# Will this change to a Trainium2 kernel pass its check?

The kernel runs 3 model parts in a row (persimmon, moonl, qwen317) on the 8 cores of one Trainium2 chip. It is written with Tile and Bass and kept as a source tree under src/, which a build step joins into one file. The check builds it, runs it in the instruction-level simulator with the race detector on, and compares the outputs with a reference. The source before the change passes.

## The change

~~~diff
--- a/src/common/attend.py
+++ b/src/common/attend.py
@@ -23,7 +23,7 @@
     def __init__(self, job, view):
         m = job.mem
         self.job, self.view = job, view
-        self.score_banks = Ring([m.banks[0:2], m.banks[2:4]])
+        self.score_pairs, self.score_banks = Ring([m.banks[0:2], m.banks[2:4]]), m.ring(*view.score_banks)
         self.flip_banks, self.mix_bank = m.ring(4, 5), m.banks[6]
         self.out_banks, self.late_banks = m.ring(7), m.ring(7, 0, 1, 2, 3)
         self.third_banks = m.ring(3)
@@ -59,8 +59,9 @@
             yield self.output(self.late_banks)
     def scores(self, u):
         job, pe = self.job, self.job.pe
-        banks = self.score_banks.next()
-        u.pair, u.banks = banks[0].pair, banks if u.keys > 512 else banks[:1]
+        u.banks = self.score_pairs.next() if u.keys > 512 else [self.score_banks.next()]
+        u.pair = u.banks[0].pair
+        u.s = u.pair[:, : u.keys] if u.keys > 512 else u.banks[0].f32[:, : u.keys]
         job.touch(u.pair, job.mem.table16, *self.view.operands[0])
         hold(pe, *(b.free for b in u.banks), *self.view.score_marks(u.tile))
         for start in range(0, u.keys, 512):
@@ -68,14 +69,14 @@
             terms = self.view.score_terms(u.head, u.tile, slice(start, stop))
             for j, (q, k) in enumerate(terms):
                 ends = stop < u.keys and j == len(terms) - 1
-                pe.matmul(u.pair[:, start:stop], q, k, start=j == 0, stop=ends)
-        u.scored = job.P.tick(pe.matmul(u.pair[:, u.keys - 128 : u.keys], job.ident, job.causal, start=False, stop=True))
+                pe.matmul(u.s[:, start:stop], q, k, start=j == 0, stop=ends)
+        u.scored = job.P.tick(pe.matmul(u.s[:, u.keys - 128 : u.keys], job.ident, job.causal, start=False, stop=True))
     def soften(self, u):
         job = self.job
         u.probs, room = self.probs.next(), self.rooms.next()
         top, u.total = room[:, 0:1], room[:, 1:2]
         job.touch(u.pair, self.room, u.probs.t)
-        u.p, s = u.probs.t[:, : u.keys], u.pair[:, : u.keys]
+        u.p, s = u.probs.t[:, : u.keys], u.s
         hold(job.dve, u.scored)
         maxed = job.V.tick(job.dve.tensor_reduce(top, s, AX.X, Op.max, negate=True))
         hold(job.act, maxed, u.probs.free)
--- a/src/moonl/attention.py
+++ b/src/moonl/attention.py
@@ -5,6 +5,7 @@
 class View:
     prefix, heads, chunks, chunks_a_step = "m_", HEADS, 3, 3
     dve_copies = maximum_last = True
+    score_banks = 0, 1, 2
     def __init__(self, job, marks):
         self.job, self.mem, self.marks = job, job.mem, marks
         m = job.mem
--- a/src/persimmon/attention.py
+++ b/src/persimmon/attention.py
@@ -3,6 +3,7 @@
 class View:
     prefix, heads, chunks, chunks_a_step = "p_", HEADS, 4, 1
     dve_copies = False
+    score_banks = 0, 2
     maximum_last = False
     def __init__(self, job):
         self.job, self.mem = job, job.mem
--- a/src/persimmon/middle.py
+++ b/src/persimmon/middle.py
@@ -8,7 +8,7 @@
 def blocks_of(ap, n):
     return ap[:, : BLOCKS * n].rearrange("p (k r) -> p k r", k=BLOCKS)
 def sum_columns(job, group, banks):
-    m, act, dve, tiles = job.mem, job.act, job.dve, GROUPS[group]
+    m, act, tiles = job.mem, job.act, GROUPS[group]
     half, first, width = tiles[0] // 3, RUN * (tiles[0] % 3), RUN * len(tiles) * BLOCKS
     rows, received, res = getattr(m, f"rows{half}"), [getattr(m, f"recv{t}") for t in tiles], getattr(m, f"resP{group}")
     job.touch(rows, res, m.sumsP)
@@ -20,22 +20,25 @@
     hold(act, full)
     for i, bank in enumerate(banks):
         cut = slice(share * i, share * i + share)
-        copied = job.A.tick(act.activation(m.sumsP[:, cut], bank.f32[:, :share], Act.Copy))
-    hold(dve, copied)
-    for i, bank in enumerate(banks):
-        bank.free = job.V.tick(dve.tensor_copy(flat[:, share * i : share * i + share], bank.f32[:, :share]))
-    return copied, bank.free
-def center(job, group, summed, bank):
-    m, act, dve, n, (copied, kept) = job.mem, job.act, job.dve, RUN * len(GROUPS[group]), summed
-    res, sums, centered = getattr(m, f"resP{group}"), blocks_of(m.sumsP, n), blocks_of(m.centeredP, n)
-    job.touch(res, m.sumsP, m.centeredP, m.squaresP, m.scaledP, m.vec_cols, bank.pair)
-    full = totals(job, lambda k: sums[:, k, :], BLOCKS, n, bank, copied)
-    hold(dve, full, kept)
-    mean = over_blocks(bank.f32[:, :n], BLOCKS)
-    bank.free = job.V.tick(dve.scalar_tensor_tensor(centered, mean, -1.0 / WIDTH, res[:], Op.mult, Op.add))
-    hold(act, bank.free)
+        act.activation(m.sumsP[:, cut], bank.f32[:, :share], Act.Copy)
+        bank.free = job.A.tick(act.activation(flat[:, cut], bank.f32[:, :share], Act.Copy))
+    return bank.free
+def mean(job, group, copied, bank):
+    m, n = job.mem, RUN * len(GROUPS[group])
+    sums = blocks_of(m.sumsP, n)
+    job.touch(m.sumsP, m.meansP)
+    hold(job.act, totals(job, lambda k: sums[:, k, :], BLOCKS, n, bank, copied))
+    bank.free = job.A.tick(job.act.activation(m.meansP[:, :n], bank.f32[:, :n], Act.Copy, scale=-1.0 / WIDTH))
+    return bank.free
+def center(job, group, totalled):
+    m, act, dve, n = job.mem, job.act, job.dve, RUN * len(GROUPS[group])
+    res, centered = getattr(m, f"resP{group}"), blocks_of(m.centeredP, n)
+    job.touch(res, m.centeredP, m.squaresP, m.scaledP, m.meansP, m.vec_cols)
+    hold(dve, totalled)
+    last = job.V.tick(dve.tensor_tensor(centered, res[:], over_blocks(m.meansP[:, :n], BLOCKS), Op.add))
+    hold(act, last)
     squared = job.A.tick(act.activation(m.squaresP[:, : BLOCKS * n], m.centeredP[:, : BLOCKS * n], Act.Square))
-    hold(dve, bank.free)
+    hold(dve, last)
     gain = over_rows(all_columns(job, "persimmon_g_m", BLOCKS), n)
     return squared, job.V.tick(dve.tensor_tensor(blocks_of(m.scaledP, n), centered, gain, Op.mult))
 def root(job, group, centered, bank):
--- a/src/persimmon/plan.py
+++ b/src/persimmon/plan.py
@@ -55,6 +55,7 @@
     for name, dtype, at in (("sums", BF16, 162816), ("squares", BF16, 164352), ("centered", F32, 165888), ("scaled", F32, 168960)):
         put(f"{name}P", (128, 768), dtype, at, (1, 4))
     put("rootsP", (128, 48), F32, 172032, (1, 4))
+    put("meansP", (128, 48), F32, 172224, (1, 4))
     for i in range(2):
         put(f"relu{i}", (128, 384), F32, 151552 + 1536 * i, (3, 4))
     attend.place(mem, "p_", 173056, (1, 2))
--- a/src/persimmon/program.py
+++ b/src/persimmon/program.py
@@ -57,12 +57,13 @@
         with job.section():
             summed = middle.sum_columns(job, group, [m.banks[5]])
             advance(steps, 1)
-            centered = middle.center(job, group, summed, m.banks[4])
+            totalled = middle.mean(job, group, summed, m.banks[4])
             advance(steps, 1)
-            rooted = middle.root(job, group, centered, m.banks[5])
+            centered = middle.center(job, group, totalled)
             advance(steps, 1)
+            rooted = middle.root(job, group, centered, m.banks[4])
+            rows = tile(t)
             normed = middle.norm(job, group, rooted)
-            rows = tile(t)
         x.scatter(received[t][:], rows[:])
         x.gather(getattr(m, f"gathered{group}")[:], normed[:])
     with job.section():
@@ -74,7 +75,7 @@
         up.blocks(0, range(0, 4))
         summed = middle.sum_columns(job, 2, m.banks[6:8])
         up.blocks(0, range(4, 5))
-        centered = middle.center(job, 2, summed, m.banks[4])
+        centered = middle.center(job, 2, middle.mean(job, 2, summed, m.banks[4]))
         up.blocks(0, range(5, 6))
         normed = middle.norm(job, 2, middle.root(job, 2, centered, m.banks[5]))
     x.gather(m.gathered2[:, :, :8], normed[:, :8])
~~~

## Review

The change alters score banks in attend.py, the Persimmon middle functions and adds meansP at byte 172224. What does the first part of the present src/common/attend.py hold?

~~~text
$ cat -n src/common/attend.py | sed -n '1,80p'
1	from concourse import mybir
2	from src.common.arena import BF16, F32
3	from src.common.order import Ring, Slot, hold
4	Op, Act = mybir.AluOpType, mybir.ActivationFunctionType
5	AX = mybir.AxisListType
6	def place(mem, prefix, at, phases):
7	    for i in range(2):
8	        mem.place(f"{prefix}probs{i}", (128, 768), BF16, at + 1536 * i, phases)
9	        mem.place(f"{prefix}probsT{i}", (128, 768), BF16, at + 3072 + 1536 * i, phases)
10	        mem.place(f"{prefix}mixT{i}", (128, 256), BF16, at + 6144 + 512 * i, phases)
11	    mem.place(f"{prefix}soft_room", (128, 8), F32, at + 7168, phases)
12	def advance(steps, n):
13	    for _ in range(n):
14	        assert next(steps) is None
15	def finish(steps):
16	    while (done := next(steps)) is None:
17	        pass
18	    return done
19	class Unit:
20	    def __init__(self, tile, head):
21	        self.tile, self.head, self.keys = tile, head, 128 * (tile + 1)
22	class Attention:
23	    def __init__(self, job, view):
24	        m = job.mem
25	        self.job, self.view = job, view
26	        self.score_banks = Ring([m.banks[0:2], m.banks[2:4]])
27	        self.flip_banks, self.mix_bank = m.ring(4, 5), m.banks[6]
28	        self.out_banks, self.late_banks = m.ring(7), m.ring(7, 0, 1, 2, 3)
29	        self.third_banks = m.ring(3)
30	        pair = lambda name: Ring([Slot(getattr(m, f"{view.prefix}{name}{i}")) for i in range(2)])
31	        self.probs, self.flips, self.mixes = pair("probs"), pair("probsT"), pair("mixT")
32	        self.room = getattr(m, f"{view.prefix}soft_room")
33	        self.rooms = Ring([self.room[:, 2 * i : 2 * i + 2] for i in range(4)])
34	        self.chunks, self.copies = [], []
35	    def tiles(self, tiles, send):
36	        units = [Unit(t, h) for t in tiles for h in range(self.view.heads)]
37	        n = len(units)
38	        last = self.view.maximum_last
39	        for i in range(-2, n + 1):
40	            if i + 2 < n:
41	                self.scores(units[i + 2])
42	            if 0 <= i + 1 < n and not last:
43	                self.soften(units[i + 1])
44	            done = [self.output(self.out_banks)] if len(self.chunks) > 1 and self.view.chunks_a_step > 1 else []
45	            if 0 <= i < n:
46	                self.flip(units[i])
47	            if i >= 1:
48	                self.mix(units[i - 1])
49	            if 0 <= i + 1 < n and last:
50	                self.soften(units[i + 1])
51	            if self.chunks:
52	                done.append(self.output(self.out_banks))
53	            if self.chunks and self.view.chunks_a_step > 2:
54	                done.append(self.output(self.third_banks if i > 3 else self.out_banks))
55	            if i >= 1 and units[i - 1].head == self.view.heads - 1:
56	                self.collect(units[i - 1], send())
57	            yield done[-1] if done else None
58	        while self.chunks:
59	            yield self.output(self.late_banks)
60	    def scores(self, u):
61	        job, pe = self.job, self.job.pe
62	        banks = self.score_banks.next()
63	        u.pair, u.banks = banks[0].pair, banks if u.keys > 512 else banks[:1]
64	        job.touch(u.pair, job.mem.table16, *self.view.operands[0])
65	        hold(pe, *(b.free for b in u.banks), *self.view.score_marks(u.tile))
66	        for start in range(0, u.keys, 512):
67	            stop = min(start + 512, u.keys)
68	            terms = self.view.score_terms(u.head, u.tile, slice(start, stop))
69	            for j, (q, k) in enumerate(terms):
70	                ends = stop < u.keys and j == len(terms) - 1
71	                pe.matmul(u.pair[:, start:stop], q, k, start=j == 0, stop=ends)
72	        u.scored = job.P.tick(pe.matmul(u.pair[:, u.keys - 128 : u.keys], job.ident, job.causal, start=False, stop=True))
73	    def soften(self, u):
74	        job = self.job
75	        u.probs, room = self.probs.next(), self.rooms.next()
76	        top, u.total = room[:, 0:1], room[:, 1:2]
77	        job.touch(u.pair, self.room, u.probs.t)
78	        u.p, s = u.probs.t[:, : u.keys], u.pair[:, : u.keys]
79	        hold(job.dve, u.scored)
80	        maxed = job.V.tick(job.dve.tensor_reduce(top, s, AX.X, Op.max, negate=True))
~~~

The lines showed the score banks as two pairs (line 26), late_banks over banks 7, 0, 1, 2, 3 (line 28) and third_banks over bank 3 (line 29). The change lets Moonlight score into banks 0, 1, 2. What do the remaining lines of attend.py free, and with which tick?

~~~text
$ cat -n src/common/attend.py | sed -n '80,159p'
80	        maxed = job.V.tick(job.dve.tensor_reduce(top, s, AX.X, Op.max, negate=True))
81	        hold(job.act, maxed, u.probs.free)
82	        u.exped = job.A.tick(job.act.activation(u.p, s, Act.Exp, bias=top, accum_out=u.total))
83	        for bank in u.banks:
84	            bank.free = u.exped
85	    def flip(self, u):
86	        job, dve, pe = self.job, self.job.dve, self.job.pe
87	        hold(dve, u.exped)
88	        inverted = job.V.tick(dve.reciprocal(u.total, u.total))
89	        hold(dve, inverted)
90	        ready = job.V.tick(dve.tensor_scalar(u.p, u.p, u.total, None, Op.mult))
91	        u.bank = self.flip_banks.next()
92	        job.touch(u.bank.pair, self.room, u.probs.t, job.mem.table16)
93	        hold(pe, ready, u.bank.free)
94	        for k in range(u.tile + 1):
95	            cut = slice(128 * k, 128 * k + 128)
96	            last = pe.transpose(u.bank.b16[:, cut], u.p[:, cut], job.ident)
97	        u.probs.free = u.turned = job.P.tick(last)
98	    def mix(self, u):
99	        job, pe, view = self.job, self.job.pe, self.view
100	        u.flips = self.flips.next()
101	        job.touch(u.flips.t, self.mix_bank.pair, u.bank.pair, *view.operands[1])
102	        hold(job.dve, u.turned, u.flips.free)
103	        u.bank.free = job.V.tick(job.dve.tensor_copy(u.flips.t[:, : u.keys], u.bank.b16[:, : u.keys]))
104	        hold(pe, u.bank.free, *view.value_marks(u.tile))
105	        if u.head == 0:
106	            hold(pe, self.mix_bank.free)
107	        rows, cols = view.mix_place(u.head)
108	        for k in range(u.tile + 1):
109	            flipped = u.flips.t[:, 128 * k : 128 * k + 128]
110	            last = pe.matmul(self.mix_bank.f32[rows, cols], view.values(u.head, k), flipped, start=k == 0, stop=k == u.tile)
111	        u.flips.free = u.mixed = job.P.tick(last)
112	    def collect(self, u, out):
113	        job, slot = self.job, self.mixes.next()
114	        job.touch(slot.t, self.mix_bank.pair)
115	        hold(job.act, u.mixed, slot.free)
116	        self.mix_bank.free = job.A.tick(job.act.activation(slot.t[:], self.mix_bank.f32[:, :256], Act.Copy))
117	        self.chunks = [(u.tile, slot, self.mix_bank.free, out, n) for n in range(self.view.chunks)]
118	    def output(self, banks):
119	        job, pe, view = self.job, self.job.pe, self.view
120	        tile, slot, mixed, out, n = self.chunks.pop(0)
121	        bank, cut = banks.next(), slice(512 * n, 512 * n + 512)
122	        job.touch(bank.pair, slot.t, out, *view.operands[2])
123	        hold(pe, mixed, bank.free, *view.out_marks)
124	        for k in range(2):
125	            last = pe.matmul(bank.f32, slot.t[:, 128 * k : 128 * k + 128], view.out_weights(k, cut), start=k == 0, stop=k == 1)
126	        slot.free = self.read = job.P.tick(last)
127	        if (banks is self.late_banks or view.dve_copies) and n % 2:
128	            hold(job.dve, slot.free)
129	            bank.free = job.V.tick(job.dve.tensor_copy(out[:, cut], bank.f32))
130	        else:
131	            hold(job.act, slot.free)
132	            bank.free = job.A.tick(job.act.activation(out[:, cut], bank.f32, Act.Copy))
133	        self.copies.append(bank.free)
134	        if n == view.chunks - 1:
135	            copies, self.copies = self.copies, []
136	            return tile, out, copies
~~~

Lines 82 to 84, inside soften, free a unit's score banks, and line 41 scores a unit before the previous one is softened. Open hazards: a pair and a single bank meeting, bank sharing with banks passed to sum_columns, mean and root, and meansP at 172224. Where are the heads, order and tiles calls written?

~~~text
$ grep -rnE 'HEADS\b|\.tiles\(|ORDER|GROUPS =|advance\(|attention\.begin|Attention\(' src
src/handover.py:3:from src.moonl.config import ORDER
src/handover.py:65:    steps = attention.begin(job, projection.marks).tiles(ORDER, job.send_rows)
src/handover.py:68:        advance(steps, 2)
src/handover.py:75:        advance(steps, 2)
src/moonl/config.py:2:HEADS, PLAIN, TURNED, VALUE = 2, 128, 64, 128
src/moonl/config.py:6:ORDER = (0, 1, 4, 3, 2)
src/moonl/config.py:7:GROUPS = ((0, 1), (4,), (3, 2))
src/moonl/project.py:4:from src.moonl.config import BLOCKS, HALVES, HEADS, LATENT_BLOCKS, PLAIN, SCALE, TILES, TURNED
src/moonl/project.py:27:    for h in range(HEADS):
src/moonl/project.py:62:        for h in range(HEADS):
src/moonl/project.py:78:        for h in range(HEADS):
src/moonl/project.py:105:        for h in range(HEADS):
src/moonl/project.py:111:        values = m.wlift[:].rearrange("p k (h e) -> p k h e", h=HEADS)
src/moonl/attention.py:4:from src.moonl.config import HEADS, VALUE
src/moonl/attention.py:6:    prefix, heads, chunks, chunks_a_step = "m_", HEADS, 3, 3
src/moonl/attention.py:36:    return Attention(job, View(job, marks))
src/moonl/program.py:3:from src.moonl.config import ORDER, WIDTH
src/moonl/program.py:12:    for t in ORDER[:3]:
src/moonl/program.py:17:        advance(steps, 1)
src/moonl/program.py:20:    scatter(ORDER[3], rows)
src/moonl/program.py:26:    scatter(ORDER[4], rows)
src/common/attend.py:12:def advance(steps, n):
src/persimmon/config.py:2:HEADS, HEAD, TURN = 4, 64, 16
src/persimmon/config.py:3:COLS = HEADS * HEAD
src/persimmon/config.py:6:GROUPS = ((0, 1), (2,), (3, 4, 5))
src/persimmon/attention.py:2:from src.persimmon.config import HEAD, HEADS
src/persimmon/attention.py:4:    prefix, heads, chunks, chunks_a_step = "p_", HEADS, 4, 1
src/persimmon/attention.py:25:    return Attention(job, View(job))
src/persimmon/program.py:18:        steps = attention.begin(job).tiles(range(6), job.send_rows)
src/persimmon/program.py:19:        advance(steps, 2)
src/persimmon/program.py:59:            advance(steps, 1)
src/persimmon/program.py:61:            advance(steps, 1)
src/persimmon/program.py:63:            advance(steps, 1)
~~~

The list showed Moonlight starting tiles with ORDER at handover.py 65, and HEADS 2 at moonl/config.py 2. What does src/persimmon/program.py set as tile order, groups and banks around the changed section?

~~~text
$ cat -n src/persimmon/program.py | sed -n '1,80p'
1	from src.common.attend import advance, finish
2	from src.common.warm import keep
3	from src.persimmon import attention, middle, mlp, tail
4	from src.persimmon.opening import Opening
5	def opening(job, vectors):
6	    m, x, waiting = job.mem, job.exchange, []
7	    def step():
8	        done = next(steps)
9	        if done:
10	            job.result([done[1]], done[2])
11	            waiting.append(done[:2])
12	    with x.block([m.first1[:]], sends=1):
13	        with job.section():
14	            first = Opening(job)
15	        x.gather(m.first1[:], m.firstT1[:])
16	    with job.section():
17	        first.projections(vectors)
18	        steps = attention.begin(job).tiles(range(6), job.send_rows)
19	        advance(steps, 2)
20	        for t in (3, 4, 5):
21	            for i in range(4):
22	                first.quarter(t, i)
23	                step()
24	                if i == 0:
25	                    first.flip(t - 2, 7)
26	                    first.measure(t - 1)
27	                if i == 1:
28	                    first.finish(t - 1)
29	            first.begin(t)
30	        step()
31	        keep(job, job.mem.banks[5], 3)
32	        first.flip(4, 7)
33	        first.measure(5)
34	        step()
35	        keep(job, job.mem.banks[4], 3)
36	        step()
37	        keep(job, job.mem.banks[5], 3)
38	        first.finish(5)
39	        step()
40	        keep(job, job.mem.banks[4], 3)
41	        first.flip(5, 7)
42	        first.close()
43	    return first.own, steps, waiting
44	def attention_and_up(job, own, steps, waiting, begun, raised):
45	    m, x, job.own_marks = job.mem, job.exchange, own
46	    received = m.numbered("recv", range(6))
47	    def tile(t):
48	        _, rows, copies = finish(steps)
49	        job.result([rows], copies)
50	        return rows
51	    for t, rows in waiting:
52	        x.scatter(received[t][:], rows[:])
53	    with job.section():
54	        rows = tile(2)
55	    x.scatter(received[2][:], rows[:])
56	    for group, t in ((0, 3), (1, 4)):
57	        with job.section():
58	            summed = middle.sum_columns(job, group, [m.banks[5]])
59	            advance(steps, 1)
60	            centered = middle.center(job, group, summed, m.banks[4])
61	            advance(steps, 1)
62	            rooted = middle.root(job, group, centered, m.banks[5])
63	            advance(steps, 1)
64	            normed = middle.norm(job, group, rooted)
65	            rows = tile(t)
66	        x.scatter(received[t][:], rows[:])
67	        x.gather(getattr(m, f"gathered{group}")[:], normed[:])
68	    with job.section():
69	        rows = tile(5)
70	    x.scatter(received[5][:], rows[:])
71	    assert next(steps, None) is None
72	    up = mlp.Up(job)
73	    with job.section():
74	        up.blocks(0, range(0, 4))
75	        summed = middle.sum_columns(job, 2, m.banks[6:8])
76	        up.blocks(0, range(4, 5))
77	        centered = middle.center(job, 2, summed, m.banks[4])
78	        up.blocks(0, range(5, 6))
79	        normed = middle.norm(job, 2, middle.root(job, 2, centered, m.banks[5]))
80	    x.gather(m.gathered2[:, :, :8], normed[:, :8])
~~~

ORDER is (0, 1, 4, 3, 2) with two heads, so Moonlight's unit 3 takes bank 0 of the ring 0, 1, 2 and unit 4 takes the pair 0:2, scored before unit 3 is softened. Persimmon takes tiles 0 to 5 with four heads. Do ring slots share the Bank objects of m.banks, and what bytes do pair and f32 cover?

~~~text
$ cat -n src/common/arena.py | sed -n '1,80p'
1	from concourse import mybir
2	from src.common.order import Ring
3	F32, BF16 = mybir.dt.float32, mybir.dt.bfloat16
4	SIZE = {F32: 4, BF16: 2}
5	BASE = 16512
6	BYTES = 212736
7	class Bank:
8	    def __init__(self, pair, half):
9	        self.pair = pair
10	        self.f32 = pair[:, 512 * half : 512 * half + 512]
11	        self.b16 = self.f32.bitcast(BF16)
12	        self.free = None
13	class Arena:
14	    def __init__(self, nc):
15	        self.nc, self.placed, self.mem = nc, [], {}
16	        self.slab = nc.alloc_sbuf_tensor("slab", [128, BYTES], mybir.dt.uint8)
17	        self.pairs = [nc.alloc_psum_tensor(f"pair{i}", [128, 1024], F32) for i in range(4)]
18	        self.banks = [Bank(self.pairs[i // 2], i % 2) for i in range(8)]
19	    def place(self, name, shape, dtype, at, phases):
20	        size = SIZE[dtype]
21	        for n in shape[1:]:
22	            size *= n
23	        assert at % 32 == 0 and at + size <= BYTES, (name, at, size)
24	        for other, lo, hi, first, last in self.placed:
25	            apart = at >= hi or lo >= at + size or phases[0] > last or first > phases[1]
26	            assert apart, f"{name} at {at}+{size} meets {other} at {lo}..{hi}"
27	        self.placed.append((name, at, at + size, *phases))
28	        self.mem[name] = self.nc.alloc_sbuf_tensor_at(name, list(shape), dtype, offset=BASE + at)
29	        return self.mem[name]
30	    def __getattr__(self, name):
31	        return self.__dict__["mem"][name]
32	    def numbered(self, name, numbers):
33	        return [self.mem[f"{name}{i}"] for i in numbers]
34	    def ring(self, *numbers):
35	        return Ring(self.banks[i] for i in numbers)
~~~

Arena ring slots are the objects of m.banks (line 35), pair covers both halves of one 1024-column tensor, and place asserts that live byte ranges stay apart (lines 24 to 26). The assertion decides meansP: what are the placements around line 55 of src/persimmon/plan.py, including tiles placed by a loop whose end is computed?

~~~text
$ cat -n src/persimmon/plan.py | sed -n '1,70p'
1	import concourse.bass as bass
2	from src.common import attend
3	from src.common.arena import BF16, F32
4	EIGHT = ("core_a", "core_b", "hbm")
5	SHARDS = {
6	    **{f"persimmon_w_{n}": (None, EIGHT) for n in ("q", "k", "v", "up")},
7	    **{f"persimmon_b_{n}": (EIGHT,) for n in ("q", "k", "v", "up")},
8	    **{f"persimmon_w_{n}": (EIGHT, None) for n in ("o", "down")},
9	}
10	VECTORS = [f"persimmon_{n}" for n in ("g_m", "b_m", "b_up", "b_down")]
11	def place(mem):
12	    put = mem.place
13	    for t in range(3):
14	        put(f"input{t}", (128, 2048), BF16, 4096 * t, (0, 0))
15	    put("first1", (128, 8, 16, 48), BF16, 12288, (0, 0))
16	    put("gathered0", (128, 8, 16, 32), BF16, 24576, (1, 4))
17	    put("gathered1", (128, 8, 16, 16), BF16, 32768, (1, 4))
18	    put("gathered2", (128, 8, 16, 48), BF16, 36864, (1, 4))
19	    put("hT", (128, 16, 768), BF16, 24576, (0, 0))
20	    for i in range(6):
21	        put(f"recv{i}", (128, 2048), BF16, 4096 * i, (1, 11))
22	    put("wqkv", (128, 3, 16, 256), BF16, 49152, (0, 0))
23	    put("wup", (128, 16, 1024), BF16, 73728, (0, 4))
24	    put("wdn0", (128, 2, 2048), BF16, 106496, (3, 6))
25	    put("wdn1", (128, 6, 2048), BF16, 114688, (0, 6))
26	    put("qz", (128, 4, 768), BF16, 106496, (0, 2))
27	    put("wo", (128, 2, 2048), BF16, 139264, (0, 2))
28	    put("kT", (128, 2, 768), BF16, 147456, (1, 2))
29	    put("v", (128, 6, 256), BF16, 153600, (0, 2))
30	    put("hidT", (128, 8, 6, 128), BF16, 139264, (3, 6))
31	    for i in range(2):
32	        put(f"qk{i}", (128, 8, 64), F32, 156672 + 2048 * i, (0, 0))
33	        put(f"turned{i}", (128, 8, 64), F32, 160768 + 2048 * i, (0, 0))
34	        put(f"squares{i}", (128, 8, 64), F32, 164864 + 2048 * i, (0, 0))
35	        put(f"crossed{i}", (128, 8, 32), F32, 168960 + 1024 * i, (0, 0))
36	        put(f"qkr{i}", (128, 512), BF16, 171008 + 1024 * i, (0, 0))
37	        put(f"qk_sums{i}", (128, 16), F32, 180288 + 64 * i, (0, 1))
38	    put("turn_a", (128, 6, 2, 64), F32, 206432, (0.5, 0.5))
39	    put("turn_b", (128, 6, 2, 32), F32, 193536, (0.5, 0.5))
40	    put("angles", (128, 2, 6, 16), BF16, 177792, (0, 0))
41	    put("head_gain", (128, 2, 64), F32, 183744, (0, 0))
42	    put("small_rows", (1, 896), BF16, 184256, (0, 0))
43	    put("norm_cols16", (128, 2, 16), BF16, 179968, (0, 0))
44	    put("norm_cols", (128, 2, 16), F32, 180032, (0, 0))
45	    put("qkv_bias", (128, 768), BF16, 190976, (0.5, 0.5))
46	    put("room_b", (128, 32), F32, 180416, (0, 0))
47	    put("first_room", (128, 11, 48), F32, 186304, (0, 0))
48	    put("normed1", (48, 2048), BF16, 173056, (0, 0))
49	    put("table32", (128, 608), F32, 181248, (0, 0))
50	    put("vec_rows", (128, 128), BF16, 186048, (0, 0))
51	    for g, (n, at) in enumerate(((32, 156672), (16, 158720), (48, 159744))):
52	        put(f"resP{g}", (128, 16, n), F32, at, (1, 7))
53	    for half, at in enumerate((162816, 171008)):
54	        put(f"yP{half}", (128, 16, 48), BF16, at, (5, 9))
55	    for name, dtype, at in (("sums", BF16, 162816), ("squares", BF16, 164352), ("centered", F32, 165888), ("scaled", F32, 168960)):
56	        put(f"{name}P", (128, 768), dtype, at, (1, 4))
57	    put("rootsP", (128, 48), F32, 172032, (1, 4))
58	    for i in range(2):
59	        put(f"relu{i}", (128, 384), F32, 151552 + 1536 * i, (3, 4))
60	    attend.place(mem, "p_", 173056, (1, 2))
61	    for i in range(3):
62	        put(f"send{i}", (128, 2048), BF16, 181248 + 4096 * i, (1, 10))
63	    put("firstT1", (128, 16, 48), BF16, 195072, (0, 0))
64	    put("flipped0", (128, 16, 32), BF16, 193536, (1, 4))
65	    put("flipped1", (128, 16, 16), BF16, 194560, (1, 4))
66	    put("flipped2", (128, 16, 48), BF16, 195072, (1, 4))
67	    put("rows0", (49, 2048), BF16, 196608, (0, 9))
68	    put("rows1", (49, 2048), BF16, 200704, (0, 9))
69	    for t in range(6):
70	        put(f"page{t}", (128, 2048), BF16, 106496 + 4096 * t if t < 4 else 139264 + 4096 * (t - 4), (7, 7))
~~~

In src/persimmon/plan.py the range 172224 to 172416 meets qkr1 (phase 0) and yP1 (phases 5 to 9), neither within phases 1 to 4, and nothing else there by those lines. Separately, which marks does Moonlight's score_marks return for tile 4, and could one of them order unit 4 behind unit 3's soften?

~~~text
$ cat -n src/moonl/attention.py | sed -n '1,40p'
1	from concourse import mybir
2	from src.common.attend import Attention
3	from src.common.order import hold
4	from src.moonl.config import HEADS, VALUE
5	class View:
6	    prefix, heads, chunks, chunks_a_step = "m_", HEADS, 3, 3
7	    dve_copies = maximum_last = True
8	    def __init__(self, job, marks):
9	        self.job, self.mem, self.marks = job, job.mem, marks
10	        m = job.mem
11	        self.operands = [m.qnT, m.knT, m.qrz, m.krT], [m.v2], [m.wo2]
12	        self.out_marks = (job.wo2_ready,)
13	    def score_marks(self, tile):
14	        upto = slice(0, tile + 1)
15	        return [self.marks["qn"][tile], self.marks["qr"][tile], self.job.qr_cleared, *self.marks["kn"][upto], *self.marks["kr"][upto]]
16	    def score_terms(self, head, tile, keys):
17	        m = self.mem
18	        flat = lambda t: t.rearrange("p t i -> p (t i)")
19	        plain = (m.qnT[:, head, tile, :], flat(m.knT[:, head])[:, keys])
20	        return [plain, (m.qrz[:, head, tile, :], flat(m.krT[:])[:, keys])]
21	    def value_marks(self, tile):
22	        return self.marks["v"][: tile + 1]
23	    def values(self, head, block):
24	        return self.mem.v2[:, block, VALUE * head : VALUE * head + VALUE]
25	    def mix_place(self, head):
26	        return slice(0, 128), slice(128 * head, 128 * head + 128)
27	    def out_weights(self, block, cut):
28	        return self.mem.wo2[:, block, cut]
29	def silence_copy(job):
30	    m = job.mem
31	    job.touch(m.wo2, m.core_flags)
32	    hold(job.pool, job.wo2_mark, job.flag_mark)
33	    rows = m.wo2[:, 0, :]
34	    job.wo2_ready = job.G.tick(job.pool.tensor_scalar(rows, rows, m.core_flags[:, 0:1], None, mybir.AluOpType.mult))
35	def begin(job, marks):
36	    return Attention(job, View(job, marks))
~~~

The place in which Moonlight's steps are advanced decides what stands between units 3 and 4. Which instructions and sections stand around each advance in src/handover.py?

~~~text
$ cat -n src/handover.py | sed -n '55,105p'
55	        asked = projection.queries(0)
56	        job.result([m.tokens0], [asked])
57	        lat = enter.flip_latent(job, 1, ready, m.banks[7])
58	    x.gather(m.latent1[:], lat[:])
59	    return projection
60	def down_and_entry(job):
61	    m, x, banks, pages = job.mem, job.exchange, job.mem.ring(0, 1, 2, 3), tail.pages(job)
62	    job.xT_marks, job.normed_mark, job.latn_read = [None, None], None, None
63	    job.kcache_marks = [None] * 4
64	    projection = second_half(job, banks, *first_half(job, banks))
65	    steps = attention.begin(job, projection.marks).tiles(ORDER, job.send_rows)
66	    with job.section():
67	        projection.keys_values(0)
68	        advance(steps, 2)
69	        last = tail.columns_out(job, (5,), m.banks[4])
70	        tail.rows_out(job, 0, job.xT_marks[0], [m.banks[5], m.banks[7]])
71	        job.rows1_marks = tail.rows_out(job, 1, last, [m.banks[6], m.banks[4]])
72	    for i in (0, 2, 4):
73	        x.to_first(pages[i : i + 2], i)
74	    with job.section():
75	        advance(steps, 2)
76	        projection.banks, projection.swap_banks = m.ring(0, 1, 7), m.ring(4)
77	        projection.arrange(1)
78	        asked = projection.queries(1)
79	        job.result([m.tokens1], [asked])
80	        projection.keys_values(1)
81	        qwen317_plan.load_small(job, [asked])
82	    with job.tc.If(job.rank < 1):
83	        x.store_own(job.outs[0], pages, range(6))
84	        x.store_others(job.outs[0], pages, range(6))
85	    return steps
~~~

The answer is that handover.py 76 gives the projection banks 0, 1 and 7 right after step i=1, when the changed unit 3 sits unsoftened in bank 0. What do its middle functions touch, hold and free?

~~~text
$ cat -n src/persimmon/middle.py | sed -n '1,75p'
1	from concourse import mybir
2	from src.common.columns import RUN, block_sums, over_blocks, over_rows, roots, totals
3	from src.common.order import hold
4	from src.common.tables import all_columns
5	from src.common.tables import own as own_selection
6	from src.persimmon.config import BLOCKS, EPS, GROUPS, WIDTH
7	Op, Act = mybir.AluOpType, mybir.ActivationFunctionType
8	def blocks_of(ap, n):
9	    return ap[:, : BLOCKS * n].rearrange("p (k r) -> p k r", k=BLOCKS)
10	def sum_columns(job, group, banks):
11	    m, act, dve, tiles = job.mem, job.act, job.dve, GROUPS[group]
12	    half, first, width = tiles[0] // 3, RUN * (tiles[0] % 3), RUN * len(tiles) * BLOCKS
13	    rows, received, res = getattr(m, f"rows{half}"), [getattr(m, f"recv{t}") for t in tiles], getattr(m, f"resP{group}")
14	    job.touch(rows, res, m.sumsP)
15	    hold(job.pe, *job.own_marks[half])
16	    selection = own_selection(job, 48)[:, first : first + RUN * len(tiles)]
17	    full = block_sums(job, received, BLOCKS, banks, (rows, selection))
18	    job.result(received, [full])
19	    flat, share = res[:].rearrange("p k r -> p (k r)"), width // len(banks)
20	    hold(act, full)
21	    for i, bank in enumerate(banks):
22	        cut = slice(share * i, share * i + share)
23	        copied = job.A.tick(act.activation(m.sumsP[:, cut], bank.f32[:, :share], Act.Copy))
24	    hold(dve, copied)
25	    for i, bank in enumerate(banks):
26	        bank.free = job.V.tick(dve.tensor_copy(flat[:, share * i : share * i + share], bank.f32[:, :share]))
27	    return copied, bank.free
28	def center(job, group, summed, bank):
29	    m, act, dve, n, (copied, kept) = job.mem, job.act, job.dve, RUN * len(GROUPS[group]), summed
30	    res, sums, centered = getattr(m, f"resP{group}"), blocks_of(m.sumsP, n), blocks_of(m.centeredP, n)
31	    job.touch(res, m.sumsP, m.centeredP, m.squaresP, m.scaledP, m.vec_cols, bank.pair)
32	    full = totals(job, lambda k: sums[:, k, :], BLOCKS, n, bank, copied)
33	    hold(dve, full, kept)
34	    mean = over_blocks(bank.f32[:, :n], BLOCKS)
35	    bank.free = job.V.tick(dve.scalar_tensor_tensor(centered, mean, -1.0 / WIDTH, res[:], Op.mult, Op.add))
36	    hold(act, bank.free)
37	    squared = job.A.tick(act.activation(m.squaresP[:, : BLOCKS * n], m.centeredP[:, : BLOCKS * n], Act.Square))
38	    hold(dve, bank.free)
39	    gain = over_rows(all_columns(job, "persimmon_g_m", BLOCKS), n)
40	    return squared, job.V.tick(dve.tensor_tensor(blocks_of(m.scaledP, n), centered, gain, Op.mult))
41	def root(job, group, centered, bank):
42	    m, n, (squared, scaled) = job.mem, RUN * len(GROUPS[group]), centered
43	    squares = blocks_of(m.squaresP, n)
44	    job.touch(m.squaresP, m.rootsP)
45	    return scaled, roots(job, lambda k: squares[:, k, :], BLOCKS, m.rootsP[:, :n], bank, 1.0 / WIDTH, EPS, squared)
46	def norm(job, group, rooted):
47	    m, dve, V, n, out = job.mem, job.dve, job.V, RUN * len(GROUPS[group]), getattr(job.mem, f"flipped{group}")
48	    scaled = blocks_of(m.scaledP, n)
49	    job.touch(m.scaledP, m.rootsP, m.vec_cols)
50	    hold(dve, *rooted)
51	    last = V.tick(dve.tensor_tensor(scaled, scaled, over_blocks(m.rootsP[:, :n], BLOCKS), Op.mult))
52	    hold(dve, last)
53	    bias = over_rows(all_columns(job, "persimmon_b_m", BLOCKS), n)
54	    normed = V.tick(dve.tensor_tensor(out[:], scaled, bias, Op.add))
55	    job.result([out], [normed])
56	    return out
~~~

The middle functions rest on totals and over_blocks in src/common/columns.py. Does totals touch the bank's pair, and which waits does it place before its matmuls?

~~~text
$ cat -n src/common/columns.py | sed -n '1,60p'
1	from src.common.norms import inverse_root
2	from src.common.order import hold
3	from src.common.tables import adder
4	RUN = 16
5	def sums(job, tiles, blocks, bank):
6	    pe, pick, n = job.pe, adder(job, 0, RUN), len(tiles) * blocks
7	    job.touch(job.mem.table16, bank.pair)
8	    hold(pe, bank.free)
9	    for at in range(n):
10	        tile, k = tiles[at // blocks], at % blocks
11	        out = bank.f32[:, RUN * at : RUN * at + RUN]
12	        last = pe.matmul(out, tile[:, 128 * k : 128 * k + 128], pick, start=at == 0, stop=at == n - 1)
13	    return job.P.tick(last)
14	def block_sums(job, tiles, blocks, banks, base=None):
15	    pe, pick, n, share = job.pe, adder(job, 0, RUN), RUN * len(tiles), blocks // len(banks)
16	    job.touch(job.mem.table16, *(b.pair for b in banks))
17	    hold(pe, *(b.free for b in banks))
18	    place = lambda k: (banks[k // share].f32, n * (k % share))
19	    for k in range(blocks if base else 0):
20	        out, at = place(k)
21	        pe.matmul(out[:, at : at + n], base[0][:, 128 * k : 128 * k + 128], base[1], start=k % share == 0, stop=False)
22	    for k in range(blocks):
23	        out, at = place(k)
24	        for j, tile in enumerate(tiles):
25	            first, ends = not base and k % share == j == 0, k % share == share - 1 and j == len(tiles) - 1
26	            cut = slice(at + RUN * j, at + RUN * j + RUN)
27	            last = pe.matmul(out[:, cut], tile[:, 128 * k : 128 * k + 128], pick, start=first, stop=ends)
28	    return job.P.tick(last)
29	def totals(job, parts, blocks, n, bank, ready):
30	    pe = job.pe
31	    job.touch(job.mem.ones, bank.pair)
32	    hold(pe, ready, job.ones_ready, bank.free)
33	    for k in range(blocks):
34	        last = pe.matmul(bank.f32[:, :n], job.mem.ones[:], parts(k), start=k == 0, stop=k == blocks - 1)
35	    return job.P.tick(last)
36	def roots(job, squares, blocks, out, bank, scale, eps, squared):
37	    n = out.shape[-1]
38	    bank.free = inverse_root(job, out, bank.f32[:, :n], scale, eps, totals(job, squares, blocks, n, bank, squared))
39	    return bank.free
40	def over_rows(columns, n):
41	    return columns.unsqueeze(2).broadcast_to([128, columns.shape[-1], n])
42	def over_blocks(rows, blocks):
43	    return rows.unsqueeze(1).broadcast_to([128, blocks, rows.shape[-1]])
~~~

Totals touches and holds the bank (columns.py 31 and 32). For the Moonlight hazard, the projection's second half is the one that follows the change of its ring to 0, 1, 7. Does it write bank 0 while unit 3 waits there, and do any waits in it follow the DVE of unit 3?

~~~text
$ cat -n src/moonl/project.py | sed -n '31,110p'
31	class Projection:
32	    def __init__(self, job):
33	        m = job.mem
34	        self.job, self.banks, self.swap_banks = job, m.ring(0, 1, 2, 3), m.ring(4, 5)
35	        self.marks = {n: [None] * TILES for n in ("qn", "qr", "kn", "kr", "v")}
36	        self.turned = self.moved = None
37	    def columns(self, half, weights, blocks, source):
38	        job, pe, width = self.job, self.job.pe, 128 * len(HALVES[half])
39	        bank = self.banks.next()
40	        job.touch(bank.pair)
41	        hold(pe, bank.free)
42	        for k in range(blocks):
43	            last = pe.matmul(bank.f32[:, :width], weights(k), source(k), start=k == 0, stop=k == blocks - 1)
44	        return bank, job.P.tick(last)
45	    def note(self, name, half, mark):
46	        for t in HALVES[half]:
47	            self.marks[name][t] = mark
48	    def queries(self, half):
49	        job, m, pe, dve, act, V = self.job, self.job.mem, self.job.pe, self.job.dve, self.job.act, self.job.V
50	        tokens, tiles = getattr(m, f"tokens{half}"), HALVES[half]
51	        width, part = 128 * len(tiles), slice(tiles[0], tiles[-1] + 1)
52	        source = lambda k: tokens[:, :, k, :]
53	        by_core = lambda ap: ap.rearrange("p (r t i) -> p r t i", r=8, t=len(tiles))
54	        by_tile = lambda ap: ap.rearrange("p t (r i) -> p r t i", r=8)
55	        job.touch(m.wq2, m.qnT, m.qrz, m.table16, m.turn2_0, m.turn2_1, m.qraw, m.qt, m.qx)
56	        hold(pe, *job.wq2_marks)
57	        raw = m.qraw[:, :width]
58	        bank, full = self.columns(half, lambda k: m.wq2[:, k, 256:], BLOCKS, source)
59	        hold(act, full, self.turned)
60	        dst = by_tile(raw.rearrange("p (t c) -> p t c", t=len(tiles)))
61	        bank.free = copied = job.A.tick(act.activation(dst, by_core(bank.f32[:, :width]), Act.Copy))
62	        for h in range(HEADS):
63	            bank, full = self.columns(half, lambda k: m.wq2[:, k, PLAIN * h : PLAIN * h + PLAIN], BLOCKS, source)
64	            hold(act, full)
65	            dst = by_tile(m.qnT[:, h, part, :])
66	            bank.free = job.A.tick(act.activation(dst, by_core(bank.f32[:, :width]), Act.Copy, scale=SCALE))
67	            self.note("qn", half, bank.free)
68	        swapped = self.swap_banks.next()
69	        job.touch(swapped.pair)
70	        hold(pe, copied, swapped.free)
71	        done = job.P.tick(pe.matmul(swapped.f32[:, :width], swap(job), raw, start=True, stop=True))
72	        flat = lambda t: t[:, part, :].rearrange("p t c -> p (t c)")
73	        hold(dve, copied, job.turn2_ready)
74	        dve.tensor_tensor(m.qt[:, :width], raw, flat(m.turn2_0), Op.mult)
75	        hold(dve, done)
76	        swapped.free = V.tick(dve.tensor_tensor(m.qx[:, :width], swapped.f32[:, :width], flat(m.turn2_1), Op.mult))
77	        hold(dve, swapped.free)
78	        for h in range(HEADS):
79	            rows = slice(TURNED * h, TURNED * h + TURNED)
80	            dst = m.qrz[rows, h, part, :].rearrange("p t c -> p (t c)")
81	            self.turned = V.tick(dve.tensor_tensor(dst, m.qt[rows, :width], m.qx[rows, :width], Op.add))
82	        self.note("qr", half, self.turned)
83	        return full
84	    def arrange(self, half):
85	        job, m, tiles, marks = self.job, self.job.mem, HALVES[half], []
86	        latent, part = getattr(m, f"latent{half}"), slice(tiles[0], tiles[-1] + 1)
87	        job.touch(m.krT, m.latp)
88	        by_tile = lambda ap: ap.rearrange("p t (r i) -> p r t i", r=8)
89	        for k in range(LATENT_BLOCKS + 1):
90	            dst = m.latp[:, k, part, :] if k < LATENT_BLOCKS else m.krT[:, part, :]
91	            src = latent[:, :, k, :].rearrange("p r (t i) -> p r t i", i=16)
92	            if k % 2:
93	                marks.append(job.A.tick(job.act.activation(by_tile(dst), src, Act.Copy)))
94	            else:
95	                marks.append(job.V.tick(job.dve.tensor_copy(by_tile(dst), src)))
96	        self.moved = marks[:LATENT_BLOCKS]
97	        self.note("kr", half, marks[-1])
98	        job.result([latent], marks[-2:])
99	    def keys_values(self, half):
100	        job, m, pe, dve, act, tiles = self.job, self.job.mem, self.job.pe, self.job.dve, self.job.act, HALVES[half]
101	        part, width = slice(tiles[0], tiles[-1] + 1), 128 * len(tiles)
102	        job.touch(m.wlift, m.knT, m.v2, m.latp)
103	        hold(pe, job.wlift_mark, *self.moved)
104	        source = lambda k: m.latp[:, k, part, :].rearrange("p t c -> p (t c)")
105	        for h in range(HEADS):
106	            bank, full = self.columns(half, lambda k: m.wlift[:, k, 256 * h : 256 * h + PLAIN], LATENT_BLOCKS, source)
107	            hold(act, full)
108	            dst = m.knT[:, h, part, :].rearrange("p t c -> p (t c)")
109	            bank.free = job.A.tick(act.activation(dst, bank.f32[:, :width], Act.Copy))
110	            self.note("kn", half, bank.free)
~~~

Columns takes the next bank of the ring 0, 1, 7, so queries(1) overwrites bank 0 holding unit 3; project's queries and keys_values free the banks that columns takes by ACT copies (lines 61, 66, 109). The lines read showed no wait that orders unit 4's scores after unit 3's soften. Left open: Tile's ordering of qkr1's last read before meansP's first write. What does the check report?

## Verdict

1. Change: Moonlight units of 512 keys or fewer take banks 0, 1, 2 in turn; larger ones take pairs 0:2, 2:4.
2. With ORDER (0, 1, 4, 3, 2) and two heads, units 0 to 3 take banks 0, 1, 2, 0; unit 4 (640 keys) takes banks 0 and 1. Formerly pairs alternated, so unit 3 had bank 2.
3. Step i=2 runs scores(4), then flip(2), mix(1) and then soften(3) (attend.py 39 to 50). Unit 3's mark is put on its bank in soften(3) (82 to 84), so at scores(4) bank 0 carries no mark of unit 3. score_marks (moonl/attention.py 15) names projection results. DVE's soften(3) waits for unit 3's score. PE's write to bank 0 and the DVE and ACT reads are unordered in one section: this should fire.
4. Also, handover.py 76 gives the projection bank 0 while unit 3 lies there unread, so its values are lost as well.
5. Persimmon: units 0 to 15 keep banks 0 and 2; unit 15 is in bank 2 when unit 16 takes 0:2. Flip banks alternate 4 and 5, so sum on 5, mean on 4 and root on 4 after three advances meet the idle bank.
6. meansP spans 172224 to 172416 (172224 + 48 x 4); the plan lines read show no tile overlapping it in phases 1 to 4. Its order after qkr1 stays open, weighed low, as rootsP lies on qkr1 likewise.
7. Heaviest risk: step 3, likely reported as a race.

Forecast: data race.

## The check

~~~text
tile_stack_persimmon_moonl_qwen317.py: 44 modules, 2395 lines
E   concourse.bass_interp.WorkerRaceCondition: Worker process crashed during simulation: 2 (exit code 1), 3 (exit code 1), 4 (exit code 1), 6 (exit code 1), 7 (exit code 1), 8 (exit code 1)
E   Worker 2 raised bass_rust.PsumBankConflict: PSUM bank conflict (core 1): DVE READ(pair0) and the earlier PE WRITE(pair0) both use PSUM bank 0, partitions 0-31, and nothing orders them: the earlier instruction is PE instruction #1718 and engine DVE is only synchronized with PE instructions through #1716. Two engines may not access one 2048-byte PSUM bank within the same 32-partition quadrant at the same time, reads included and whether or not their bytes overlap (here partitions 0-127 on PE and 0-127 on DVE): the bank is one single-ported RAM per partition and the hardware does not arbitrate. On trn2 the NEFF runs to completion and NRT reports TRAINIUM_NC_ERROR_TYPE_PSUM_COLLISION (NRT_EXEC_COMPLETED_WITH_ERR, code 1004), a colliding read can return corrupted data and a colliding Activation or DVE write is mostly dropped; measured for every pairing of a PE write, an Activation read or write and a DVE read or write in one block, clean across quadrants and across banks. Order the two with a semaphore wait, or put them on different banks. (neuron-cc's scheduler fences such pairs, in 
E   Prior Instruction I-4372 :  PE Matmult out=[dt.float32@pair0_set:[[1024, 128], [1, 512]]] in=[dt.bfloat16@timed_kernel/krT_193_set:[[640, 128], [1, 512]], dt.bfloat16@timed_kernel/qrz_231_set+512:[[1280, 128], [1, 128]]] start_tensor_calc=False stop_tensor_calc=True tile_size=(128, 128) tile_position=(0, 0)  layer=timed_kernel
E   Current Instruction I-4385 : DVE TensorReduce out=[dt.float32@timed_kernel/m_soft_room_217_set+6:[[8, 128], [1, 1]]] in=[dt.float32@pair0_set:[[1024, 128], [1, 256]]] op=AluOpType.max axis=AxisListType.X negate=True  update:S[dve_count]++1 layer=timed_kernel
E   Prior WRITE AP: PhysicalAccessPattern(ap=[[1024, 128], [1, 512]], offset=0, dtype=dt.float32, dynamic_ap_info=None, memref='pair0', memsetref='pair0_set', shape_register=None, bass_ap=None)
E   Current READ AP: PhysicalAccessPattern(ap=[[1024, 128], [1, 256]], offset=0, dtype=dt.float32, dynamic_ap_info=None, memref='pair0', memsetref='pair0_set', shape_register=None, bass_ap=None)
E   Prior Instruction Traceback:
E     File "test_sim_stack_persimmon_moonl_qwen317.py", line 1161, in test_tile_stack_persimmon_moonl_qwen317
E       _rtest()
E     File "test_sim_stack_persimmon_moonl_qwen317.py", line 867, in test_tile_stack_persimmon_moonl_qwen317
E       _ret = tile_stack_persimmon_moonl_qwen317_kernel(tc, ins, outs)
E     File "src/main.py:9, in tile_stack_persimmon_moonl_qwen317_kernel
E       schedule__run(common_job__Job(tc, ins, outs))
E     File "src/schedule.py:27, in schedule__run
E       moonl_program__attention_and_middle(job, steps)
E     File "src/moonl/program.py:14, in moonl_program__attention_and_middle
E       rows = traced()
E     File "src/moonl/program.py:9, in traced
E       _, rows, copies = common_attend__finish(steps)
E     File "src/common/attend.py:16, in common_attend__finish
E       while (done := next(steps)) is None:
E     File "src/common/attend.py:41, in tiles
E       self.scores(units[i + 2])
E     File "src/common/attend.py:72, in scores
E       pe.matmul(u.s[:, start:stop], q, k, start=j == 0, stop=ends)
E   Current Instruction Traceback:
E     File "test_sim_stack_persimmon_moonl_qwen317.py", line 1161, in test_tile_stack_persimmon_moonl_qwen317
E       _rtest()
E     File "test_sim_stack_persimmon_moonl_qwen317.py", line 867, in test_tile_stack_persimmon_moonl_qwen317
E       _ret = tile_stack_persimmon_moonl_qwen317_kernel(tc, ins, outs)
E     File "src/main.py:9, in tile_stack_persimmon_moonl_qwen317_kernel
E       schedule__run(common_job__Job(tc, ins, outs))
E     File "src/schedule.py:27, in schedule__run
E       moonl_program__attention_and_middle(job, steps)
E     File "src/moonl/program.py:14, in moonl_program__attention_and_middle
E       rows = traced()
E     File "src/moonl/program.py:9, in traced
E       _, rows, copies = common_attend__finish(steps)
E     File "src/common/attend.py:16, in common_attend__finish
E       while (done := next(steps)) is None:
...
E       self.soften(units[i + 1])
E     File "src/common/attend.py:81, in soften
E       maxed = job.V.tick(job.dve.tensor_reduce(top, s, common_attend__AX.X, common_attend__Op.max, negate=True))
E   (The other workers' errors are in this exception's `raised`, and on stderr.)
1 failed
~~~

## Finding the cause

The output named PE #1718 (attend.py 72) against the DVE read of line 81 on bank 0, the pair of units 4 and 3. A rotation that puts unit 3 on bank 2 leaves unit 1 alive on bank 0 or 1 through handover.py 69 to 71. Which banks does Persimmon's tail write there?

~~~text
$ grep -rnE 'bank|def |score_banks' src/persimmon/tail.py
7:def add_bias(job):
15:def columns_out(job, tiles, bank):
20:    full = block_sums(job, received, BLOCKS, [bank])
23:    sums = bank.f32[:, : BLOCKS * n].rearrange("p (k r) -> p k r", k=BLOCKS)
25:    bank.free = job.V.tick(add)
27:    return bank.free
28:def rows_out(job, half, ready, banks):
30:    job.touch(rows, columns, m.table16, *(b.pair for b in banks))
32:    for i, bank in enumerate(banks):
33:        hold(pe, ready, bank.free)
35:            last = pe.transpose(bank.b16[:48, 128 * k : 128 * k + 128], columns[:, share * i + k, :], job.ident)
39:            bank.free = job.V.tick(job.dve.tensor_copy(rows[:48, cut], bank.b16[:48, :]))
42:            bank.free = job.A.tick(job.act.activation(rows[:48, cut], bank.b16[:48, :], Act.Copy))
43:        marks.append(bank.free)
46:def pages(job):
~~~

How does src/moonl/attention.py now spell the ring of score banks?

~~~text
$ cat -n src/moonl/attention.py | sed -n '5,14p'
5	class View:
6	    prefix, heads, chunks, chunks_a_step = "m_", HEADS, 3, 3
7	    dve_copies = maximum_last = True
8	    score_banks = 0, 1, 2
9	    def __init__(self, job, marks):
10	        self.job, self.mem, self.marks = job, job.mem, marks
11	        m = job.mem
12	        self.operands = [m.qnT, m.knT, m.qrz, m.krT], [m.v2], [m.wo2]
13	        self.out_marks = (job.wo2_ready,)
14	    def score_marks(self, tile):
~~~

What does Moonlight's sum_columns do with bank 0, which it gets after the step i=8?

~~~text
$ cat -n src/moonl/middle.py | sed -n '1,35p'
1	from concourse import mybir
2	from src.common.columns import over_rows, roots, sums
3	from src.common.fold import fold
4	from src.common.order import hold
5	from src.common.tables import all_columns
6	from src.moonl.config import BLOCKS, EPS, GROUPS, WIDTH, places
7	Op, Act = mybir.AluOpType, mybir.ActivationFunctionType
8	def flat(ap):
9	    return ap.rearrange("p t k i -> p (t k i)")
10	def sum_columns(job, group, bank):
11	    m, act, dve, V, tiles = job.mem, job.act, job.dve, job.V, GROUPS[group]
12	    at, n = places(tiles), len(tiles)
13	    received = [getattr(m, f"recv{t}") for t in tiles]
14	    full = sums(job, received, BLOCKS, bank)
15	    job.result(received, [full])
16	    res = m.resT[:, at]
17	    width = 16 * BLOCKS * n
18	    job.touch(*(getattr(m, f"yP{t // 3}") for t in tiles), m.resT, m.squaresT, m.scaledT, m.vec_cols)
19	    hold(dve, full, *job.xT_marks)
20	    for j, t in enumerate(tiles):
21	        x = getattr(m, f"yP{t // 3}")[:, :BLOCKS, 16 * (t % 3) : 16 * (t % 3) + 16]
22	        part = bank.f32[:, 192 * j : 192 * j + 192].rearrange("p (k i) -> p k i", k=BLOCKS)
23	        bank.free = summed = V.tick(dve.tensor_tensor(m.resT[:, at.start + j], part, x, Op.add))
24	    hold(act, summed, job.normed_mark)
25	    squared = job.A.tick(act.activation(m.squaresT[:, :width], flat(res), Act.Square))
26	    hold(dve, summed)
27	    gain = over_rows(all_columns(job, "moonl_g_m", BLOCKS), 16)
28	    for j in range(n):
29	        part = slice(192 * j, 192 * j + 192)
30	        out = m.scaledT[:, part].rearrange("p (k i) -> p k i", k=BLOCKS)
31	        scaled = V.tick(dve.tensor_tensor(out, m.resT[:, at.start + j], gain, Op.mult))
32	    return group, squared, scaled
33	def root(job, summed, bank):
34	    group, squared, scaled = summed
35	    m, n = job.mem, len(GROUPS[group])
~~~

The tail takes the banks its caller hands over, 4 to 7 at handover.py 69 to 71; line 8 of moonl/attention.py is the ring; sum_columns reads and frees bank 0 at middle.py 22 and 23. In the ring 2, 0, 1 unit 3 gets bank 2. Does the check accept this rotation?

The message names PE #1718, unit 4's score matmul (attend.py 72), and unit 3's tensor_reduce on DVE (line 81), both on PSUM bank 0. Units 0 to 3 take banks 0, 1, 2, 0 from the ring in moonl/attention.py 8; unit 4, with 640 keys, takes banks 0 and 1 from score_pairs. At i=2 scores(4) is issued before soften(3), the step that would renew bank 0's free mark, so PE waits on older marks and DVE on unit 3's own score. The projection also uses banks 0, 1 and 7 at handover.py 76 while unit 3 waits. The ring 2, 0, 1 puts unit 3 on bank 2, unit 6 on bank 0 (free after soften(4) at i=3) and unit 8 on bank 2, after soften(5) at i=4. Three single banks remain.

~~~diff
--- a/src/moonl/attention.py
+++ b/src/moonl/attention.py
@@ -5,7 +5,7 @@
 class View:
     prefix, heads, chunks, chunks_a_step = "m_", HEADS, 3, 3
     dve_copies = maximum_last = True
-    score_banks = 0, 1, 2
+    score_banks = 2, 0, 1
     def __init__(self, job, marks):
         self.job, self.mem, self.marks = job, job.mem, marks
         m = job.mem
~~~

The check likely passes: unit 3 lies on bank 2, outside unit 4's pair and outside the projection's banks 0, 1 and 7, unit 6 avoids unit 5's pair, and unit 9 is softened at i=8, before sum_columns takes bank 0.

~~~text
tile_stack_persimmon_moonl_qwen317.py: 44 modules, 2395 lines
Relative error of output 0 in the simulator: 3.547e-03
Relative error of output 1 in the simulator: 4.986e-03
Relative error of output 2 in the simulator: 5.140e-03
1 passed
~~~

## Why

In the changed kernel, Moonlight's ring 0, 1, 2 (src/moonl/attention.py) gave unit 3 bank 0, while unit 4, with 640 keys, took the pair of banks 0 and 1 from a separate ring. In src/common/attend.py, scores(4) is issued before soften(3), and soften(3) is what puts unit 3's mark on its bank, so the bank 0 mark PE held on did not cover unit 3. The run raised PsumBankConflict on pair0, bank 0: the DVE tensor_reduce against the earlier PE matmul. With the ring 2, 0, 1 the check passed. That rotation also took unit 3 off the projection's banks 0, 1 and 7 (src/handover.py), so the runs do not isolate that second overlap.

With unit 4 scored before unit 3 was softened, sharing bank 0 failed; unit 3 on bank 2 and unit 4 on banks 0 and 1 held.

Read before the verdict: src/common/attend.py:1-80, src/common/attend.py:80-159, src/persimmon/program.py:1-80, src/common/arena.py:1-80, src/persimmon/plan.py:1-70, src/moonl/attention.py:1-40, src/handover.py:55-105, src/persimmon/middle.py:1-75, src/common/columns.py:1-60, src/moonl/project.py:31-110.
